# Will this change to a Trainium2 kernel pass its check?

The kernel runs 3 model parts in a row (ditxl, bertb, codegen350) on the 8 cores of one Trainium2 chip. It is written with Tile and Bass and kept as a source tree under src/, which a build step joins into one file. The check builds it, runs it in the instruction-level simulator with the race detector on, and compares the outputs with a reference. The source before the change passes.

## The change

~~~diff
--- a/src/bertb/layer.py
+++ b/src/bertb/layer.py
@@ -10,7 +10,6 @@
 DVE = "S0 S1 S2 T0 S3 T1 S4 T2 S5 T3 X0 T4 T5 X1"
 def run(c):
     loads.vectors(c)
-    loads.following(c)
     qkv.values_sp(c)
     loads.late(c)
     codegen.run(c)
@@ -30,8 +29,9 @@
     proj.pe(c)
     mlp.up_pe(c)
     mlp.down_pe(c)
+    prep.keys_pe(c, range(6))
     mlp.columns_pe(c)
-    prep.keys_pe(c, range(prep.FILLS))
+    prep.keys_pe(c, range(6, prep.FILLS))
     warm(c, 6, c.a["ck"][:, 0, :, :].rearrange("p h f -> p (h f)"), bank=6)
     preload(c, AF.Exp)
     for m in range(6):
--- a/src/bertb/loads.py
+++ b/src/bertb/loads.py
@@ -3,8 +3,8 @@
 from src.bertb.config import MY_T
 from src.bertb.plan import VECTORS
 from src.ditxl.loads import LOADS as BEFORE
-PARTS = {"up": 6, "q": 2, "k": 2, "v": 2, "o": 2, "next_up": 2, "next_down": 2, "down": 6}
-NAMES = [n for w in ("up", "q", "k", "v", "o", *VECTORS, "next_up", "next_down", "down") for n in (names(w, PARTS[w]) if w in PARTS else [w])]
+PARTS = {"up": 6, "q": 2, "k": 2, "v": 2, "o": 2, "down": 6}
+NAMES = [n for w in ("up", "q", "k", "v", "o", *VECTORS, "down") for n in (names(w, PARTS[w]) if w in PARTS else [w])]
 AT = {n: BEFORE + i for i, n in enumerate(NAMES)}
 LOADS = BEFORE + len(NAMES)
 KEYS = dict(zip(VECTORS, ("b_v", "b_o", "g_a", "b_a", "b_down", "g_m", "b_m")))
@@ -20,9 +20,6 @@
 def vectors(c):
     for n in VECTORS:
         issue(c, AT[n], c.a[n][:], c.x[f"bertb_{KEYS[n]}"][:].partition_broadcast(MY_T))
-def following(c):
-    for n in ("up", "down"):
-        issue_parts(c, AT, f"next_{n}", PARTS[f"next_{n}"], c.a[f"cw_{n}"][:], c.x[f"codegen350_w_{n}"][:, :].rearrange("(k p) c -> p k c", p=128))
 def late(c):
     c.sp.wait_ge(c.s.rx_k, PER_SEND)
     issue_parts(c, AT, "down", PARTS["down"], c.a["bw_down"][:], c.x["bertb_w_down"][:, :].rearrange("(k p) c -> p k c", p=128))
--- a/src/codegen350/attn.py
+++ b/src/codegen350/attn.py
@@ -65,7 +65,7 @@
 def back_pe(c):
     a, pe, s = c.a, c.pe, c.s
     pe.wait_ge(s.cs_dve, 4)
-    pe.wait_ge(s.cj_act, 1)
+    pe.wait_ge(s.cj_act, 2)
     for i in range(4):
         last = pe.transpose(back(c)[:, i, :], a["cp"][:, i].rearrange("p j b -> p (j b)"), a["id_b"][0:GROUPS, 0:GROUPS])
     last.then_inc(s.cv_pe, 1)
--- a/src/codegen350/layer.py
+++ b/src/codegen350/layer.py
@@ -17,12 +17,13 @@
     attn.values_pe(c)
     mlp.heads_pe(c)
     mlp.sum_pe(c)
+    qkv.rows(c, range(5, 8), True)
     qkv.act(c)
     mlp.up_act(c)
     preload(c, AF.Exp)
     attn.softmax_act(c)
     mlp.act(c)
-    qkv.rows_dve(c)
+    qkv.rows(c, range(5), False)
     qkv.dve(c)
     attn.softmax_dve(c)
     attn.values_dve(c)
--- a/src/codegen350/loads.py
+++ b/src/codegen350/loads.py
@@ -1,9 +1,9 @@
 from src.bertb.mlp import y_all
 from src.common.exchange import PER_SEND, PER_SHARED
-from src.common.stream import issue
+from src.common.stream import issue, issue_parts, names
 from src.bertb.loads import LOADS as BEFORE
 from src.codegen350.config import B, I, J
-NAMES = ["cos", "sin", "wq", "wk", "wv", "k0", "k1", "k2", "k3", "bd", "o0", "o1", "v0", "v1", "v2", "v3"]
+NAMES = ["cos", "sin", "wq", "wk", "wv", "k0", "k1", "k2", "k3", *names("up", 2), *names("down", 2), "bd", "o0", "o1", "v0", "v1", "v2", "v3"]
 AT = {n: BEFORE + i for i, n in enumerate(NAMES)}
 LOADS = BEFORE + len(NAMES)
 def cache(c, name, out, past):
@@ -18,6 +18,8 @@
     for i, n in enumerate("qkv"):
         issue(c, AT[f"w{n}"], a["cw"][:, i, :, :], x[f"codegen350_w_{n}"][:, :].rearrange("(k p) c -> p k c", p=128))
     cache(c, "k", a["ck"], x["codegen350_k_past"])
+    for n in ("up", "down"):
+        issue_parts(c, AT, n, 2, a[f"cw_{n}"][:], x[f"codegen350_w_{n}"][:, :].rearrange("(k p) c -> p k c", p=128))
     issue(c, AT["bd"], a["cbd"][:], x["codegen350_b_down"][:].partition_broadcast(B))
 def late(c):
     c.sp.wait_ge(c.s.bd_pe, 1)
--- a/src/codegen350/mlp.py
+++ b/src/codegen350/mlp.py
@@ -1,9 +1,8 @@
 from concourse import mybir
 from src.common import exchange
 from src.common.blocks import by_tiles
-from src.common.stream import landed
+from src.common.stream import landed, names
 from src.codegen350.config import B, COL_UP, D, HM, KT
-from src.bertb.loads import parts
 from src.codegen350.loads import AT
 AF, ALU = mybir.ActivationFunctionType, mybir.AluOpType
 WIDE = 512
@@ -11,8 +10,8 @@
 def at(n):
     return slice(WIDE * n, WIDE * n + WIDE)
 def up_pe(c):
-    for i in parts("next_up"):
-        c.pe.wait_ge(*landed(c, i))
+    for n in names("up", 2):
+        c.pe.wait_ge(*landed(c, AT[n]))
     c.pe.wait_ge(c.s.cj_dve, 1)
     outs = [c.a.bank(7)[:, B * m : B * m + B] for m in range(HM)]
     by_tiles(c.nc, outs, lambda m, k: c.a["cw_up"][:, k, 128 * m : 128 * m + 128], lambda m, k: c.a["chT"][:, k, :], KT).then_inc(c.s.cu_pe, 1)
@@ -29,8 +28,8 @@
         last = c.pool.tensor_tensor(c.a["cx"][:, lo:hi], c.a["crows"][:, src : src + hi - lo], c.a["cbd"][:, lo:hi], ALU.add)
     last.then_inc(c.s.cx_pool, 1)
 def down_pe(c):
-    for i in parts("next_down"):
-        c.pe.wait_ge(*landed(c, i))
+    for n in names("down", 2):
+        c.pe.wait_ge(*landed(c, AT[n]))
     c.pe.wait_ge(c.s.cu_act, 1)
     for n in (0, 1):
         for m in range(HM):
@@ -62,7 +61,7 @@
     v.tensor_copy(a["cslice"][:], a.bank(6)[0:B, 0:128]).then_inc(s.cd_dve, 1)
     v.wait_ge(s.cx_pool, 1)
     v.wait_ge(s.rx_sum, exchange.PER_SEND)
-    v.tensor_tensor(a["cy"][:], a["call"][:].rearrange("p r f -> p (r f)"), a["cx"][:], ALU.add).then_inc(s.cd_dve, 1)
+    result(c, v, 0)
 def send_parts(c):
     c.pool.wait_ge(c.s.cd_dve, 1)
     c.pool.wait_ge(c.s.cd_act, 1)
@@ -70,4 +69,9 @@
 def send_slice(c):
     c.pool.wait_ge(c.s.cd_dve, 2)
     exchange.gather(c, c.a["call"][:], c.a["cslice"][:], c.s.rx_sum)
+    c.pool.wait_ge(c.s.rx_sum, exchange.PER_SEND)
+    result(c, c.pool, 1)
+def result(c, engine, n):
+    total = c.a["call"][:].rearrange("p r f -> p (r f)")[:, at(n)]
+    engine.tensor_tensor(c.a["cy"][:, at(n)], total, c.a["cx"][:, at(n)], ALU.add)
 
--- a/src/codegen350/qkv.py
+++ b/src/codegen350/qkv.py
@@ -3,24 +3,30 @@
 from src.common.stream import landed
 from src.codegen350.config import B, COL_B, COL_G, HALF, J, KT, SCALE, XT
 from src.codegen350.loads import AT
-ALU = mybir.AluOpType
+ALU, AF = mybir.AluOpType, mybir.ActivationFunctionType
 def heads(ps):
     return ps[:, 0 : 2 * B].rearrange("p (h b) -> p h b", h=2)
 def by_block(ap):
     return ap.rearrange("p (j i) -> p j i", j=J)
-def rows_dve(c):
-    c.dve.wait_ge(c.s.rx_x3, PER_SEND)
-    for k in range(KT):
+def rows(c, ks, on_act):
+    engine = c.act if on_act else c.dve
+    engine.wait_ge(c.s.rx_x3, PER_SEND)
+    for k in ks:
         at = HALF * (k % XT)
         g, b = (c.a["cols"][:, col + k : col + k + 1] for col in (COL_G, COL_B))
-        last = c.dve.tensor_scalar(c.a["chT"][:, k, :].rearrange("p (r t) -> p r t", r=2), c.a["bxT3_all"][:, 6:8, at : at + HALF], g, b, op0=ALU.mult, op1=ALU.add)
-    last.then_inc(c.s.cj_dve, 1)
+        out, src = c.a["chT"][:, k, :].rearrange("p (r t) -> p r t", r=2), c.a["bxT3_all"][:, 6:8, at : at + HALF]
+        if on_act:
+            last = c.act.activation(out, src, AF.Identity, bias=b, scale=g)
+        else:
+            last = c.dve.tensor_scalar(out, src, g, b, op0=ALU.mult, op1=ALU.add)
+    last.then_inc(c.s.cj_act if on_act else c.s.cj_dve, 1)
 def pe(c):
     a, pe = c.a, c.pe
     pe.wait_ge(*landed(c, AT["wv"]))
     pe.wait_ge(c.s.ct_pool, 2)
     pe.wait_ge(c.s.ct_dve, 1)
     pe.wait_ge(c.s.cj_dve, 1)
+    pe.wait_ge(c.s.cj_act, 1)
     q, kn, vn = heads(a.bank(0)), a.bank(5)[:, 0:B], a.bank(6)[:, 0:B]
     for k in range(KT):
         for out, w, opens in (
--- a/src/ditxl/layer.py
+++ b/src/ditxl/layer.py
@@ -39,6 +39,7 @@
     mod.first_pe(c)
     mod.pack_pe(c)
     ln1.columns_pe(c)
+    qkv.warm_pe(c)
     steps(c, ATTN_PE, {"Q": qkv.pair_pe, "V": qkv.value_pe, "S": attn.scores_pe, "T": attn.turn_pe, "M": mod.second_pe, "X": attn.mix_pe})
     warm(c, 8, c.a["dw_qkv"][:, 0, :, :].rearrange("p w e -> p (w e)"))
     gates.pe(c, (6, 7, 0))
--- a/src/ditxl/qkv.py
+++ b/src/ditxl/qkv.py
@@ -1,4 +1,5 @@
 from concourse import mybir
+from src.common.blocks import warm
 from src.common.stream import landed
 from src.ditxl.config import CHUNK, COL_K, E, KT, MY_E, SCALE
 from src.ditxl.loads import AT
@@ -6,6 +7,11 @@
 PAIRS = (6, 4, 6, 6)
 def ones(c):
     c.pool.memset(c.a["dv"][:, :, :, E : E + 1], 1.0).then_inc(c.s.q_pool, 1)
+def warm_pe(c):
+    c.pe.wait_ge(c.s.m_dve, 3)
+    for n in ("wq", "wk", "wv"):
+        c.pe.wait_ge(*landed(c, AT[n]))
+    warm(c, 8, c.a["dw_qkv"][:, 0, :, :].rearrange("p w e -> p (w e)"))
 def pair_pe(c, n):
     h, which = divmod(n, 2)
     if n == 0:
~~~

## Review

The diff moves the codegen350 up and down weight loads, splits rows between two engines, splits the final addition and adds a warm-up in ditxl. How does src/codegen350/mlp.py order cy, call and cx across the engines before the change?

~~~text
$ cat -n src/codegen350/mlp.py | sed -n '1,72p'
1	from concourse import mybir
2	from src.common import exchange
3	from src.common.blocks import by_tiles
4	from src.common.stream import landed
5	from src.codegen350.config import B, COL_UP, D, HM, KT
6	from src.bertb.loads import parts
7	from src.codegen350.loads import AT
8	AF, ALU = mybir.ActivationFunctionType, mybir.AluOpType
9	WIDE = 512
10	PARTS = (2, 3)
11	def at(n):
12	    return slice(WIDE * n, WIDE * n + WIDE)
13	def up_pe(c):
14	    for i in parts("next_up"):
15	        c.pe.wait_ge(*landed(c, i))
16	    c.pe.wait_ge(c.s.cj_dve, 1)
17	    outs = [c.a.bank(7)[:, B * m : B * m + B] for m in range(HM)]
18	    by_tiles(c.nc, outs, lambda m, k: c.a["cw_up"][:, k, 128 * m : 128 * m + 128], lambda m, k: c.a["chT"][:, k, :], KT).then_inc(c.s.cu_pe, 1)
19	def up_act(c):
20	    c.act.wait_ge(c.s.cu_pe, 1)
21	    for m in range(HM):
22	        bias = c.a["cols"][:, COL_UP + m : COL_UP + m + 1]
23	        last = c.act.activation(c.a["chidT"][:, m, :], c.a.bank(7)[:, B * m : B * m + B], AF.Gelu_apprx_tanh, bias=bias)
24	    last.then_inc(c.s.cu_act, 1)
25	def rows_pool(c):
26	    c.pool.wait_ge(c.s.cx_in, 16)
27	    c.pool.wait_ge(*landed(c, AT["bd"]))
28	    for lo, hi, src in ((0, 768, 0), (768, 1024, 0)):
29	        last = c.pool.tensor_tensor(c.a["cx"][:, lo:hi], c.a["crows"][:, src : src + hi - lo], c.a["cbd"][:, lo:hi], ALU.add)
30	    last.then_inc(c.s.cx_pool, 1)
31	def down_pe(c):
32	    for i in parts("next_down"):
33	        c.pe.wait_ge(*landed(c, i))
34	    c.pe.wait_ge(c.s.cu_act, 1)
35	    for n in (0, 1):
36	        for m in range(HM):
37	            c.pe.matmul(c.a.bank(PARTS[n])[0:B, :], c.a["chidT"][:, m, :], c.a["cw_down"][:, m, at(n)], start=m == 0, stop=False)
38	def heads_pe(c):
39	    for n in ("o0", "o1"):
40	        c.pe.wait_ge(*landed(c, AT[n]))
41	    c.pe.wait_ge(c.s.cv_dve, 3)
42	    for n in (0, 1):
43	        for h in (0, 1):
44	            last = c.pe.matmul(c.a.bank(PARTS[n])[0:B, :], c.a["cmixT"][:, h, :], c.a["cw_o"][:, h, at(n)], start=False, stop=h == 1)
45	        last.then_inc(c.s.cd_pe, 1)
46	def sum_pe(c):
47	    c.pe.wait_ge(c.s.rx_part, exchange.PER_SEND)
48	    ps = c.a.bank(6)[0:B, 0:128]
49	    for r in range(8):
50	        last = c.pe.matmul(ps, c.a["id_b"][0:B, 0:B], c.a["crecv"][:, r, :], start=r == 0, stop=r == 7)
51	    last.then_inc(c.s.cd_pe, 1)
52	def half(c, n):
53	    return c.a["cpart"][:, 4 * n : 4 * n + 4, :].rearrange("p s f -> p (s f)"), c.a.bank(PARTS[n])[0:B, :]
54	def act(c):
55	    c.act.wait_ge(c.s.cd_pe, 2)
56	    c.act.copy(*half(c, 1)).then_inc(c.s.cd_act, 1)
57	def dve(c):
58	    a, v, s = c.a, c.dve, c.s
59	    v.wait_ge(s.cd_pe, 1)
60	    v.tensor_copy(*half(c, 0)).then_inc(s.cd_dve, 1)
61	    v.wait_ge(s.cd_pe, 3)
62	    v.tensor_copy(a["cslice"][:], a.bank(6)[0:B, 0:128]).then_inc(s.cd_dve, 1)
63	    v.wait_ge(s.cx_pool, 1)
64	    v.wait_ge(s.rx_sum, exchange.PER_SEND)
65	    v.tensor_tensor(a["cy"][:], a["call"][:].rearrange("p r f -> p (r f)"), a["cx"][:], ALU.add).then_inc(s.cd_dve, 1)
66	def send_parts(c):
67	    c.pool.wait_ge(c.s.cd_dve, 1)
68	    c.pool.wait_ge(c.s.cd_act, 1)
69	    exchange.all_to_all(c, c.a["crecv"][:], c.a["cpart"][:], c.s.rx_part)
70	def send_slice(c):
71	    c.pool.wait_ge(c.s.cd_dve, 2)
72	    exchange.gather(c, c.a["call"][:], c.a["cslice"][:], c.s.rx_sum)
~~~

Line 65 of mlp.py adds all of cy on DVE after cx_pool and rx_sum, with a third increment of cd_dve that the change drops; up_pe waits for the next_up loads and for cj_dve 1. In which order does codegen350/layer.py run the engines?

~~~text
$ cat -n src/codegen350/layer.py | sed -n '1,29p'
1	from concourse import mybir
2	from src.codegen350 import attn, loads, mlp, qkv
3	from src.common.blocks import preload
4	AF = mybir.ActivationFunctionType
5	SENDS = 17
6	def run(c):
7	    loads.rows(c)
8	    mlp.send_parts(c)
9	    mlp.rows_pool(c)
10	    mlp.send_slice(c)
11	    c.pool.wait_ge(c.s.tx, SENDS * c.pool.remote_dma_broadcast_local_sem_inc)
12	    qkv.pe(c)
13	    mlp.up_pe(c)
14	    attn.scores_pe(c)
15	    mlp.down_pe(c)
16	    attn.back_pe(c)
17	    attn.values_pe(c)
18	    mlp.heads_pe(c)
19	    mlp.sum_pe(c)
20	    qkv.act(c)
21	    mlp.up_act(c)
22	    preload(c, AF.Exp)
23	    attn.softmax_act(c)
24	    mlp.act(c)
25	    qkv.rows_dve(c)
26	    qkv.dve(c)
27	    attn.softmax_dve(c)
28	    attn.values_dve(c)
29	    mlp.dve(c)
~~~

Line 65 of mlp.py is the reader of call and cx on DVE, and the change gives half of it to Pool. PE runs qkv.pe before up_pe in codegen350/layer.py lines 12 and 13, so the chT wait of the former stands ahead. In which order does codegen350/qkv.py produce chT and wait for it, on PE, ACT and DVE?

~~~text
$ cat -n src/codegen350/qkv.py | sed -n '1,50p'
1	from concourse import mybir
2	from src.common.exchange import PER_SEND
3	from src.common.stream import landed
4	from src.codegen350.config import B, COL_B, COL_G, HALF, J, KT, SCALE, XT
5	from src.codegen350.loads import AT
6	ALU = mybir.AluOpType
7	def heads(ps):
8	    return ps[:, 0 : 2 * B].rearrange("p (h b) -> p h b", h=2)
9	def by_block(ap):
10	    return ap.rearrange("p (j i) -> p j i", j=J)
11	def rows_dve(c):
12	    c.dve.wait_ge(c.s.rx_x3, PER_SEND)
13	    for k in range(KT):
14	        at = HALF * (k % XT)
15	        g, b = (c.a["cols"][:, col + k : col + k + 1] for col in (COL_G, COL_B))
16	        last = c.dve.tensor_scalar(c.a["chT"][:, k, :].rearrange("p (r t) -> p r t", r=2), c.a["bxT3_all"][:, 6:8, at : at + HALF], g, b, op0=ALU.mult, op1=ALU.add)
17	    last.then_inc(c.s.cj_dve, 1)
18	def pe(c):
19	    a, pe = c.a, c.pe
20	    pe.wait_ge(*landed(c, AT["wv"]))
21	    pe.wait_ge(c.s.ct_pool, 2)
22	    pe.wait_ge(c.s.ct_dve, 1)
23	    pe.wait_ge(c.s.cj_dve, 1)
24	    q, kn, vn = heads(a.bank(0)), a.bank(5)[:, 0:B], a.bank(6)[:, 0:B]
25	    for k in range(KT):
26	        for out, w, opens in (
27	            (q[:, 0, :], a["cwq2"][:, 0, k, :], True),
28	            (kn, a["cw"][:, 1, k, :], True),
29	            (q[:, 1, :], a["cwq2"][:, 1, k, :], False),
30	            (vn, a["cw"][:, 2, k, :], True),
31	        ):
32	            last = pe.matmul(out, w, a["chT"][:, k, :], start=opens and k == 0, stop=k == KT - 1, skip_group_check=True)
33	    last.then_inc(c.s.cj_pe, 1)
34	def dve(c):
35	    a, v = c.a, c.dve
36	    q, kn = heads(a.bank(0)), a.bank(5)[:, 0:B]
37	    v.wait_ge(c.s.cj_pe, 1)
38	    v.wait_ge(c.s.ct_pool, 3)
39	    for s in (0, 1):
40	        at = slice(64 * s, 64 * s + 64)
41	        last = v.tensor_scalar(a["cqb"][at, :, :, :, s], q[at].rearrange("p h (j i) -> p h j i", j=J), SCALE, None, op0=ALU.mult)
42	    last.then_inc(c.s.cj_dve, 1)
43	    v.drain()
44	    for s in (0, 1):
45	        at = slice(64 * s, 64 * s + 64)
46	        last = v.tensor_tensor(a["cprod"][at, :, s, :], by_block(kn[at]), a["cqb"][at, s, :, :, s], ALU.mult)
47	    last.then_inc(c.s.cj_dve, 1)
48	def act(c):
49	    c.act.wait_ge(c.s.cj_pe, 1)
50	    c.act.copy(c.a["cvn"][:], c.a.bank(6)[:, 0:B]).then_inc(c.s.cj_act, 1)
~~~

codegen350/qkv.py lines 17, 42, 47 and 50 show cj_dve and cj_act set on one engine each. Who else, in the whole of src/, names cj_act, cj_dve, cd_dve, cd_act, rx_sum or rx_x3?

~~~text
$ grep -rnE 'cj_act|cj_dve|cd_dve|cd_act|rx_sum|rx_x3|rx_part|cx_pool|cx_in|\by\b.*"cy"|"cy"' src
src/schedule.py:26:    nc.sync.dma_start(out=outs[2][:, :], in_=a["cy"][:])
src/bertb/mlp.py:65:    exchange.gather(c, a["bxT3_all"][:], a["bxT3"][:], s.rx_x3)
src/bertb/mlp.py:66:    g.wait_ge(s.rx_x3, exchange.PER_SEND)
src/codegen350/mlp.py:16:    c.pe.wait_ge(c.s.cj_dve, 1)
src/codegen350/mlp.py:26:    c.pool.wait_ge(c.s.cx_in, 16)
src/codegen350/mlp.py:30:    last.then_inc(c.s.cx_pool, 1)
src/codegen350/mlp.py:47:    c.pe.wait_ge(c.s.rx_part, exchange.PER_SEND)
src/codegen350/mlp.py:56:    c.act.copy(*half(c, 1)).then_inc(c.s.cd_act, 1)
src/codegen350/mlp.py:60:    v.tensor_copy(*half(c, 0)).then_inc(s.cd_dve, 1)
src/codegen350/mlp.py:62:    v.tensor_copy(a["cslice"][:], a.bank(6)[0:B, 0:128]).then_inc(s.cd_dve, 1)
src/codegen350/mlp.py:63:    v.wait_ge(s.cx_pool, 1)
src/codegen350/mlp.py:64:    v.wait_ge(s.rx_sum, exchange.PER_SEND)
src/codegen350/mlp.py:65:    v.tensor_tensor(a["cy"][:], a["call"][:].rearrange("p r f -> p (r f)"), a["cx"][:], ALU.add).then_inc(s.cd_dve, 1)
src/codegen350/mlp.py:67:    c.pool.wait_ge(c.s.cd_dve, 1)
src/codegen350/mlp.py:68:    c.pool.wait_ge(c.s.cd_act, 1)
src/codegen350/mlp.py:69:    exchange.all_to_all(c, c.a["crecv"][:], c.a["cpart"][:], c.s.rx_part)
src/codegen350/mlp.py:71:    c.pool.wait_ge(c.s.cd_dve, 2)
src/codegen350/mlp.py:72:    exchange.gather(c, c.a["call"][:], c.a["cslice"][:], c.s.rx_sum)
src/codegen350/attn.py:18:    pe.wait_ge(c.s.cj_dve, 2)
src/codegen350/attn.py:23:    pe.wait_ge(c.s.cj_dve, 3)
src/codegen350/attn.py:68:    pe.wait_ge(s.cj_act, 1)
src/codegen350/plan.py:17:        ("cx", (B, D), F32), ("cy", (B, D), BF),
src/codegen350/loads.py:24:    c.sp.wait_ge(c.s.rx_x3, PER_SEND)
src/codegen350/loads.py:31:    c.sp.dma_start(out=c.a["crows"][:], in_=y_all(c)[288:384, :]).then_inc(c.s.cx_in, 16)
src/codegen350/qkv.py:12:    c.dve.wait_ge(c.s.rx_x3, PER_SEND)
src/codegen350/qkv.py:17:    last.then_inc(c.s.cj_dve, 1)
src/codegen350/qkv.py:23:    pe.wait_ge(c.s.cj_dve, 1)
src/codegen350/qkv.py:42:    last.then_inc(c.s.cj_dve, 1)
src/codegen350/qkv.py:47:    last.then_inc(c.s.cj_dve, 1)
src/codegen350/qkv.py:50:    c.act.copy(c.a["cvn"][:], c.a.bank(6)[:, 0:B]).then_inc(c.s.cj_act, 1)
~~~

cd_dve 3 has no waiter, and cx_pool is awaited only by DVE at codegen350/mlp.py line 63. The change also moves part of the key preparation ahead of mlp.columns_pe on PE. In which order does bertb/layer.py issue its phases on each engine and on SP?

~~~text
$ cat -n src/bertb/layer.py | sed -n '1,48p'
1	from concourse import mybir
2	from src.common.blocks import preload, warm
3	from src.common.order import steps
4	from src.bertb import attn, loads, mlp, proj, qkv
5	from src.codegen350 import loads as codegen, prep
6	from src.ditxl import mlp as ditxl
7	AF = mybir.ActivationFunctionType
8	SENDS = 15
9	PE = "S0 S1 S2 S3 T0 S4 T1 S5 T2 X0 T3 T4 T5 X1"
10	DVE = "S0 S1 S2 T0 S3 T1 S4 T2 S5 T3 X0 T4 T5 X1"
11	def run(c):
12	    loads.vectors(c)
13	    loads.following(c)
14	    qkv.values_sp(c)
15	    loads.late(c)
16	    codegen.run(c)
17	    codegen.late(c)
18	    qkv.pool(c)
19	    ditxl.y_send(c)
20	    qkv.residual(c)
21	    proj.pool(c)
22	    prep.turn(c, c.pool, 0, c.s.ct_pool)
23	    prep.twice(c)
24	    mlp.pool(c)
25	    c.pool.wait_ge(c.s.tx, SENDS * c.pool.remote_dma_broadcast_local_sem_inc)
26	    prep.clear(c)
27	    qkv.pe(c)
28	    warm(c, 8, c.a["bw_qkv"][:, 0, 0, 0:512])
29	    steps(c, PE, {"S": attn.scores_pe, "T": attn.turn_pe, "X": attn.mix_pe})
30	    proj.pe(c)
31	    mlp.up_pe(c)
32	    mlp.down_pe(c)
33	    mlp.columns_pe(c)
34	    prep.keys_pe(c, range(prep.FILLS))
35	    warm(c, 6, c.a["ck"][:, 0, :, :].rearrange("p h f -> p (h f)"), bank=6)
36	    preload(c, AF.Exp)
37	    for m in range(6):
38	        attn.exp_act(c, m)
39	    preload(c, AF.Gelu_apprx_tanh)
40	    mlp.up_act(c)
41	    prep.keys_out(c, (0, 1, 2, 3, 4, 5, 6, 8, 10))
42	    qkv.dve(c)
43	    steps(c, DVE, {"S": attn.max_dve, "T": attn.turn_dve, "X": attn.mix_dve})
44	    proj.dve(c)
45	    mlp.up_dve(c)
46	    prep.turn(c, c.dve, 1, c.s.ct_dve)
47	    mlp.dve(c)
48	    prep.keys_out(c, prep.ON_DVE)
~~~

prep.keys_pe is split by the change into range(6) and range(6, FILLS). Which banks, semaphores and waits does codegen350/prep.py use for each fill?

~~~text
$ cat -n src/codegen350/prep.py | sed -n '1,52p'
1	from concourse import mybir
2	from src.common.blocks import transposes
3	from src.common.stream import landed
4	from src.codegen350.config import I, J, TURNED
5	from src.codegen350.loads import AT
6	ALU = mybir.AluOpType
7	FILLS = TURNED // 8
8	BANKS = (1, 2, 3, 4)
9	ON_DVE = (7, 9, 11)
10	def turn(c, engine, which, sem):
11	    a = c.a
12	    for n in ("cos", "sin", "wk" if which else "wq"):
13	        engine.wait_ge(*landed(c, AT[n]))
14	    engine.wait_ge(c.s.bu_pe, 3)
15	    w = a["cw"][:, which].rearrange("p k (h e) -> p (k h) e", h=2)[:, :, 0:32].rearrange("p n (i two) -> p n i two", two=2)
16	    even, odd = w[:, :, :, 0], w[:, :, :, 1]
17	    cos, sin = (a[t][:].unsqueeze(1).to_broadcast([128, 16, 16]) for t in ("ccos", "csin"))
18	    t = a["crot"][:, :, 16 * which : 16 * which + 16]
19	    for i, (x, y) in enumerate(((even, cos), (odd, sin), (odd, cos), (even, sin))):
20	        engine.tensor_tensor(t[:, i], x, y, ALU.mult)
21	    engine.drain()
22	    engine.tensor_tensor(even, t[:, 0], t[:, 1], ALU.subtract)
23	    engine.tensor_tensor(odd, t[:, 2], t[:, 3], ALU.add).then_inc(sem, 1)
24	def twice(c):
25	    c.pool.drain()
26	    for h in (0, 1):
27	        for s in (0, 1):
28	            last = c.pool.tensor_copy(c.a["cwq2"][:, h, :, 64 * s : 64 * s + 64], c.a["cw"][:, 0, :, 64 * h : 64 * h + 64])
29	    last.then_inc(c.s.ct_pool, 1)
30	def clear(c):
31	    for t in ("cqb", "cpb", "cprod"):
32	        last = c.pool.memset(c.a[t][:], 0.0)
33	    last.then_inc(c.s.ct_pool, 1)
34	def done_with(c, n):
35	    return (c.s.ck_dve, ON_DVE.index(n) + 1) if n in ON_DVE else (c.s.ck_act, n + 1 - sum(m < n for m in ON_DVE))
36	def keys_pe(c, fills):
37	    for n in fills:
38	        if n == 0:
39	            for j in range(J):
40	                c.pe.wait_ge(*landed(c, AT[f"k{j}"]))
41	            c.pe.wait_ge(c.s.bu_act, 3)
42	        if n >= 4:
43	            c.pe.wait_ge(*done_with(c, n - 4))
44	        units = [divmod(u, 2) for u in range(8 * n, 8 * n + 8)]
45	        ins = [c.a["ck"][:, g % I, g // I, 128 * pair : 128 * pair + 128] for g, pair in units]
46	        transposes(c.nc, c.a.bank16(BANKS[n % 4]), ins, c.a["id_b"]).then_inc(c.s.ck_pe, 1)
47	def keys_out(c, fills):
48	    for n in fills:
49	        on_dve = n in ON_DVE
50	        (c.dve if on_dve else c.act).wait_ge(c.s.ck_pe, n + 1)
51	        out = c.a["ckT"][:, 8 * n : 8 * n + 8, :].rearrange("p g s -> p (g s)")
52	        (c.dve.tensor_copy if on_dve else c.act.copy)(out, c.a.bank16(BANKS[n % 4])).then_inc(c.s.ck_dve if on_dve else c.s.ck_act, 1)
~~~

bertb/mlp.py holds down_pe and columns_pe, between which the first key fills now stand. Which banks and semaphores do they use and what do they wait for?

~~~text
$ cat -n src/bertb/mlp.py | sed -n '1,69p'
1	from concourse import mybir
2	from src.common import exchange, norms
3	from src.common.arena import BF
4	from src.common.blocks import by_tiles, transposes
5	from src.common.stream import landed
6	from src.bertb import proj
7	from src.bertb.config import D, EPS, HM, KT, MY_T, T
8	from src.bertb.loads import AT, parts
9	ALU, AF = mybir.AluOpType, mybir.ActivationFunctionType
10	WIDE = 8 * MY_T
11	OUT = ((6, slice(0, MY_T)), (7, slice(64, 64 + MY_T)))
12	def up_pe(c):
13	    for i in parts("up"):
14	        c.pe.wait_ge(*landed(c, i))
15	    c.pe.wait_ge(c.s.bp_dve, 5)
16	    for i in range(3):
17	        outs = [c.a.bank(3 + i)[:, MY_T * m : MY_T * m + MY_T] for m in range(8)]
18	        w = lambda m, k: c.a["bw_up"][:, k, 128 * (8 * i + m) : 128 * (8 * i + m) + 128]
19	        by_tiles(c.nc, outs, w, lambda m, k: c.a["bx1T"][:, MY_T * k : MY_T * k + MY_T], KT).then_inc(c.s.bu_pe, 1)
20	def up_dve(c):
21	    for i in range(3):
22	        c.dve.wait_ge(c.s.bu_pe, i + 1)
23	        bias = c.a["cols2"][:, 8 * i : 8 * i + 8].unsqueeze(2).to_broadcast([128, 8, MY_T])
24	        ps = c.a.bank(3 + i)[:, 0:WIDE]
25	        c.dve.tensor_tensor(ps.rearrange("p (m t) -> p m t", m=8), ps.rearrange("p (m t) -> p m t", m=8), bias, ALU.add).then_inc(c.s.bu_dve, 1)
26	def up_act(c):
27	    for i in range(3):
28	        c.act.wait_ge(c.s.bu_dve, i + 1)
29	        c.act.activation(c.a["bhidT"][:, WIDE * i : WIDE * i + WIDE], c.a.bank(3 + i)[:, 0:WIDE], AF.Gelu_apprx_tanh).then_inc(c.s.bu_act, 1)
30	def down_pe(c):
31	    for i in parts("down"):
32	        c.pe.wait_ge(*landed(c, i))
33	    c.pe.wait_ge(c.s.bu_act, 3)
34	    lhsTs = [c.a["bhidT"][:, MY_T * m : MY_T * m + MY_T] for m in range(HM)]
35	    proj.two_chunks(c, lhsTs, [c.a["bw_down"][:, m, :] for m in range(HM)], OUT).then_inc(c.s.bd_pe, 1)
36	def columns_pe(c):
37	    c.pe.wait_ge(c.s.bd_dve, 4)
38	    ins = [c.a["bxn"][:, 128 * k : 128 * k + 128] for k in range(KT)]
39	    transposes(c.nc, c.a.bank16(0)[:, 0 : KT * MY_T], ins, c.a["id_b"]).then_inc(c.s.bd_pe, 1)
40	def dve(c):
41	    a, s, v = c.a, c.s, c.dve
42	    v.wait_ge(s.bd_pe, 1)
43	    v.wait_ge(s.b_pool, 4)
44	    proj.add_rows(c, OUT, s.bd_dve, 1)
45	    for n in ("bgm", "bbm"):
46	        v.wait_ge(*landed(c, AT[n]))
47	    v.drain()
48	    v.scalar_tensor_tensor(a["bt"][:], a["bx1"][:], a["bmv"][:, 0:1], a["bgm"][:], op0=ALU.subtract, op1=ALU.mult)
49	    v.wait_ge(s.b_pool, 5)
50	    v.drain()
51	    v.scalar_tensor_tensor(a["by"][:], a["bt"][:], a["brstd"][:], a["bbm"][:], op0=ALU.mult, op1=ALU.add).then_inc(s.bd_dve, 1)
52	    v.drain()
53	    norms.stats(c.nc, a["by"][:], 256, a["bst"][:], a["bmv"][:], again=(0,)).then_inc(s.bd_dve, 1)
54	    v.wait_ge(s.b_pool, 6)
55	    norms.shift_scale(c.nc, a["bxn"][:], a["by"][:], a["bmv"][:, 0:1], a["brstd"][:]).then_inc(s.bd_dve, 1)
56	    v.wait_ge(s.bd_pe, 2)
57	    v.tensor_copy(a["bxT3"][:], a.bank16(0)[:, 0 : KT * MY_T]).then_inc(s.bd_dve, 1)
58	def pool(c):
59	    a, s, g = c.a, c.s, c.pool
60	    g.wait_ge(s.bd_dve, 1)
61	    norms.rstd(c, a["brstd"][:], a["bmv"][:, 1:2], EPS).then_inc(s.b_pool, 1)
62	    g.wait_ge(s.bd_dve, 3)
63	    norms.rstd(c, a["brstd"][:], a["bmv"][:, 1:2], EPS).then_inc(s.b_pool, 1)
64	    g.wait_ge(s.bd_dve, 5)
65	    exchange.gather(c, a["bxT3_all"][:], a["bxT3"][:], s.rx_x3)
66	    g.wait_ge(s.rx_x3, exchange.PER_SEND)
67	    exchange.gather_rows(c, y_all(c)[:, :], a["by"][:], s.rx_y1)
68	def y_all(c):
69	    return c.a.dram("by_dram", (T, D), BF)
~~~

Those lines show fills on banks 1 to 4 and columns_pe on bank 0. Of the banks that bertb fills before the keys, those among 1 to 4 are written again by the first six fills, so what is read from them has to have been read by then. Which banks do the lines of bertb/proj.py write and read, and with which semaphores?

~~~text
$ cat -n src/bertb/proj.py | sed -n '1,68p'
1	from concourse import mybir
2	from src.common import norms
3	from src.common.blocks import transposes, warm
4	from src.common.stream import landed
5	from src.bertb.config import CHUNK, COL_BA, COL_GA, EPS, KT, MY_T
6	from src.bertb.loads import AT, parts
7	ALU = mybir.AluOpType
8	HALF = 3 * MY_T
9	OUT = ((7, slice(0, MY_T)), (0, slice(64, 64 + MY_T)))
10	def at(n):
11	    return slice(CHUNK * n, CHUNK * n + CHUNK)
12	def two_chunks(c, lhsTs, rhss, outs):
13	    n_k = len(lhsTs)
14	    for k, (l, r) in enumerate(zip(lhsTs, rhss)):
15	        for n in (0, 1):
16	            bank, rows = outs[n]
17	            last = c.pe.matmul(c.a.bank(bank)[rows, 0:CHUNK], l, r[:, at(n)], start=k == 0, stop=k == n_k - 1)
18	    return last
19	def pe(c):
20	    a, s = c.a, c.s
21	    for half in (0, 1):
22	        c.pe.wait_ge(s.bm_dve, half + 1)
23	        ins = [a["bmix"][:, 128 * k : 128 * k + 128] for k in range(3 * half, 3 * half + 3)]
24	        transposes(c.nc, a.bank16(5 + half)[:, 0:HALF], ins, a["id_b"]).then_inc(s.bp_pe, 1)
25	    for i in parts("o"):
26	        c.pe.wait_ge(*landed(c, i))
27	    c.pe.wait_ge(s.bp_dve, 2)
28	    lhsTs = [a["bmixT"][:, MY_T * k : MY_T * k + MY_T] for k in range(KT)]
29	    two_chunks(c, lhsTs, [a["bw_o"][:, k, :] for k in range(KT)], OUT).then_inc(s.bp_pe, 1)
30	    for i in parts("up"):
31	        c.pe.wait_ge(*landed(c, i))
32	    warm(c, 12, a["bw_up"][:, 0, 0:512], bank=2)
33	    c.pe.wait_ge(s.bp_dve, 4)
34	    transposes(c.nc, a.bank16(1)[:, 0 : KT * MY_T], [a["bxn"][:, 128 * k : 128 * k + 128] for k in range(KT)], a["id_b"]).then_inc(s.bp_pe, 1)
35	def add_rows(c, outs, sem, count):
36	    v, a = c.dve, c.a
37	    for n in (0, 1):
38	        bank, rows = outs[n]
39	        v.tensor_tensor(a["bx1"][:, at(n)], a.bank(bank)[rows, 0:CHUNK], a["bx1"][:, at(n)], ALU.add)
40	    v.drain()
41	    norms.stats(c.nc, a["bx1"][:], CHUNK, a["bst"][:], a["bmv"][:]).then_inc(sem, count)
42	def dve(c):
43	    a, s, v = c.a, c.s, c.dve
44	    for half in (0, 1):
45	        v.wait_ge(s.bp_pe, half + 1)
46	        v.tensor_copy(a["bmixT"][:, HALF * half : HALF * half + HALF], a.bank16(5 + half)[:, 0:HALF]).then_inc(s.bp_dve, 1)
47	    v.wait_ge(s.bp_pe, 3)
48	    v.wait_ge(s.b_pool, 2)
49	    add_rows(c, OUT, s.bp_dve, 1)
50	    v.wait_ge(s.b_pool, 3)
51	    norms.shift_scale(c.nc, a["bxn"][:], a["bx1"][:], a["bmv"][:, 0:1], a["brstd"][:]).then_inc(s.bp_dve, 1)
52	    v.wait_ge(s.bp_pe, 4)
53	    for k in range(KT):
54	        t = slice(MY_T * k, MY_T * k + MY_T)
55	        g, b = (a["cols"][:, col + k : col + k + 1] for col in (COL_GA, COL_BA))
56	        last = v.tensor_scalar(a["bx1T"][:, t], a.bank16(1)[:, t], g, b, op0=ALU.mult, op1=ALU.add)
57	    last.then_inc(s.bp_dve, 1)
58	def pool(c):
59	    g, a, s = c.pool, c.a, c.s
60	    g.wait_ge(s.bp_dve, 3)
61	    norms.rstd(c, a["brstd"][:], a["bmv"][:, 1:2], EPS).then_inc(s.b_pool, 1)
62	    g.wait_ge(s.bp_dve, 4)
63	    g.drain()
64	    norms.shift_scale_on(g, a["bx1"][:], a["bx1"][:], a["bmv"][:, 0:1], a["brstd"][:])
65	    for other, op in (("bga", ALU.mult), ("bt", ALU.add)):
66	        g.drain()
67	        last = g.tensor_tensor(a["bx1"][:], a["bx1"][:], a[other][:], op)
68	    last.then_inc(s.b_pool, 1)
~~~

The new Pool half of the addition reads cx, which rows_pool wrote on the same engine, with no drain between in the diff. The reads of cx on Pool stand after exchange.gather and a wait for rx_sum in send_slice. Which instructions does common/exchange.py put on Pool for a gather, and which semaphores do they carry?

~~~text
$ cat -n src/common/exchange.py | sed -n '1,10p'
1	PER_SEND = 16
2	PER_SHARED = 32
3	def send(c, out, src, rx, **how):
4	    return c.pool.remote_dma_broadcast_einops(out, src, rx, c.s.tx, **how)
5	def gather(c, out, src, rx):
6	    return send(c, out, src, rx, repeat="R p f -> S p R f")
7	def all_to_all(c, out, src, rx):
8	    return send(c, out, src, rx, rearrange="R p S f -> S p R f")
9	def gather_rows(c, out, src, rx):
10	    return send(c, out, src, rx, repeat="R p f -> S (R p) f")
~~~

exchange.gather is one call of remote_dma_broadcast_einops on Pool, given rx and c.s.tx. What do docs/ state about the race detector, a write that is still in flight on Pool, and a later read or send on that same engine?

~~~text
$ grep -rnE '[Rr]ace detector.*(drain|wait|engine|GpSimd|Pool)|(tile_critical).*(drain|wait|engine|sem)|drain\(\)|read-after-write' docs
(library or docs, not printed)
~~~

The docs listing pointed to engines/04-gpsimd-engine.md line 145, on unwaited pairs on Pool, and to 02-tile.md line 118: from one instruction to the next inside tc.tile_critical(), Tile puts no waits of its own. Does the Pool page count the write of cx followed by a read of cx, without a wait for cx_pool, as unordered?

~~~text
$ cat -n docs/trainium-docs/engines/04-gpsimd-engine.md | sed -n '108,158p'
(library or docs, not printed)
~~~

The Pool page, lines 133 to 145, says of raw Bass that a Q7 core can go on to the following Pool instruction while other cores still write the output of the current one, and that the detector reports the pair left without a wait when an instruction reads partitions that a different Q7 core wrote in the one just before. The decisive pair is cx: rows_pool writes it on Pool, the new result reads it on Pool, with cx_pool awaited only by DVE at codegen350/mlp.py line 63. Does the check report the cx pair?

## Verdict

1. The change moves half of the last addition from DVE to Pool. Before, DVE line 63 of codegen350/mlp.py waited for cx_pool, so cx was complete before line 65 read it.
2. Now Pool reads cx after rows_pool wrote it on Pool (lines 28 to 30), with no wait for cx_pool and no drain. Its waits between are cd_dve 2 and rx_sum. DVE raises cd_dve 2 at line 62, before its cx_pool wait; sum_pe's rx_part comes from send_parts, ahead of rows_pool. So neither value proves cx complete, unless the gather itself does; that was not shown and is the open point. The Pool page, lines 133 to 145, says of raw Bass that a Q7 core can go on to the following Pool instruction while other cores still write the output of the current one; the reported pair it describes reads partitions that a different Q7 core wrote in the instruction just before, so it does not name the cx pair itself. This risk weighs most.
3. Other hazards. chT: qkv.pe waits cj_dve and cj_act 1, and up_pe follows on PE; back_pe waits cj_act 2. Key fills: banks 1 to 4 were read before bp_dve 5 and bu_act 3; columns_pe uses bank 0; fills 0 to 5 wait for the loads k0 to k3 and for ACT (bu_act 3, ck_act 1 and 2), not for DVE's key copies, so no cycle is seen. cd_dve 3 has no waiter.
4. Outcome: likely a data race on cx.

Forecast: data race.

## The check

~~~text
tile_stack_ditxl_bertb_codegen350.py: 37 modules, 1655 lines
E   concourse.bass_interp.WorkerRaceCondition: Worker process crashed during simulation: 1 (exit code 1), 4 (exit code 1), 6 (exit code 1), 7 (exit code 1), 8 (exit code 1)
E   Worker 1 raised bass_rust.RaceCondition: Single-core race (core 0)
E   READ(timed_kernel/cx_2573) without proper synchronization with prior op WRITE(timed_kernel/cx_2573) which is Pool instruction #79, but this READ is only synchronized with Pool instructions through #78.
E   Prior Instruction I-2574 :  PL TensorTensor wait:S[k_load10]>=64 out=[dt.float32@timed_kernel/cx_2573_set:[[1024, 96], [1, 768]]] in=[dt.bfloat16@timed_kernel/crows_2564_set:[[768, 96], [1, 768]], dt.bfloat16@timed_kernel/cbd_1722_set:[[1024, 96], [1, 768]]] op=AluOpType.add  layer=timed_kernel
E   Current Instruction I-2582 :  PL TensorTensor wait:S[k_rx_sum]>=16 out=[dt.bfloat16@timed_kernel/cy_2581_set+512:[[1024, 96], [1, 512]]] in=[dt.float32@timed_kernel/call_2577_set+512:[[1024, 96], [1, 512]], dt.float32@timed_kernel/cx_2573_set+512:[[1024, 96], [1, 512]]] op=AluOpType.add  layer=timed_kernel
E   Prior WRITE AP: PhysicalAccessPattern(ap=[[1024, 96], [1, 768]], offset=0, dtype=dt.float32, dynamic_ap_info=None, memref='timed_kernel/cx_2573', memsetref='timed_kernel/cx_2573_set', shape_register=None, bass_ap=None)
E   Current READ AP: PhysicalAccessPattern(ap=[[1024, 96], [1, 512]], offset=512, dtype=dt.float32, dynamic_ap_info=None, memref='timed_kernel/cx_2573', memsetref='timed_kernel/cx_2573_set', shape_register=None, bass_ap=None)
E   Shadow view of prior WRITE:2453
E   Shadow view of current READ:2469
E   Prior Instruction Traceback:
E     File "test_sim_stack_ditxl_bertb_codegen350.py", line 1161, in test_tile_stack_ditxl_bertb_codegen350
E       _rtest()
E     File "test_sim_stack_ditxl_bertb_codegen350.py", line 867, in test_tile_stack_ditxl_bertb_codegen350
E       _ret = tile_stack_ditxl_bertb_codegen350_kernel(tc, ins, outs)
E     File "src/main.py:7, in tile_stack_ditxl_bertb_codegen350_kernel
E       schedule__program(tc, ins, outs)
E     File "src/schedule.py:24, in schedule__program
E       codegen350_layer__run(c)
E     File "src/codegen350/layer.py:9, in codegen350_layer__run
E       codegen350_mlp__rows_pool(c)
E     File "src/codegen350/mlp.py:28, in codegen350_mlp__rows_pool
E       last = c.pool.tensor_tensor(c.a["cx"][:, lo:hi], c.a["crows"][:, src : src + hi - lo], c.a["cbd"][:, lo:hi], codegen350_mlp__ALU.add)
E   Current Instruction Traceback:
E     File "test_sim_stack_ditxl_bertb_codegen350.py", line 1161, in test_tile_stack_ditxl_bertb_codegen350
E       _rtest()
E     File "test_sim_stack_ditxl_bertb_codegen350.py", line 867, in test_tile_stack_ditxl_bertb_codegen350
E       _ret = tile_stack_ditxl_bertb_codegen350_kernel(tc, ins, outs)
E     File "src/main.py:7, in tile_stack_ditxl_bertb_codegen350_kernel
E       schedule__program(tc, ins, outs)
E     File "src/schedule.py:24, in schedule__program
E       codegen350_layer__run(c)
E     File "src/codegen350/layer.py:10, in codegen350_layer__run
E       codegen350_mlp__send_slice(c)
E     File "src/codegen350/mlp.py:73, in codegen350_mlp__send_slice
E       codegen350_mlp__result(c, c.pool, 1)
E     File "src/codegen350/mlp.py:76, in codegen350_mlp__result
E       engine.tensor_tensor(c.a["cy"][:, codegen350_mlp__at(n)], total, c.a["cx"][:, codegen350_mlp__at(n)], codegen350_mlp__ALU.add)
E   caused by RuntimeError: in instruction I-2582: OpDebugInfo(OpDebugInfoData { op_name: None, tensorizer_id: None, filename: Some("tile_stack_ditxl_bertb_codegen350.py"), lineno: Some(1056), bass_funcname: Some("codegen350_mlp__result"), kernel_name: Some("test_tile_stack_ditxl_bertb_codegen350:timed_kernel"), 
E   (The other workers' errors are in this exception's `raised`, and on stderr.)
1 failed
~~~

## Finding the cause

The run answered yes: the detector names the READ of cx by I-2582, called from line 73, against the WRITE by I-2574, at line 28, and says Pool is covered through #78 while the write is #79. How do the changed lines of codegen350/mlp.py stand around result and send_slice, and does any of them wait for cx_pool on Pool?

~~~text
$ cat -n src/codegen350/mlp.py | sed -n '22,77p'
22	        last = c.act.activation(c.a["chidT"][:, m, :], c.a.bank(7)[:, B * m : B * m + B], AF.Gelu_apprx_tanh, bias=bias)
23	    last.then_inc(c.s.cu_act, 1)
24	def rows_pool(c):
25	    c.pool.wait_ge(c.s.cx_in, 16)
26	    c.pool.wait_ge(*landed(c, AT["bd"]))
27	    for lo, hi, src in ((0, 768, 0), (768, 1024, 0)):
28	        last = c.pool.tensor_tensor(c.a["cx"][:, lo:hi], c.a["crows"][:, src : src + hi - lo], c.a["cbd"][:, lo:hi], ALU.add)
29	    last.then_inc(c.s.cx_pool, 1)
30	def down_pe(c):
31	    for n in names("down", 2):
32	        c.pe.wait_ge(*landed(c, AT[n]))
33	    c.pe.wait_ge(c.s.cu_act, 1)
34	    for n in (0, 1):
35	        for m in range(HM):
36	            c.pe.matmul(c.a.bank(PARTS[n])[0:B, :], c.a["chidT"][:, m, :], c.a["cw_down"][:, m, at(n)], start=m == 0, stop=False)
37	def heads_pe(c):
38	    for n in ("o0", "o1"):
39	        c.pe.wait_ge(*landed(c, AT[n]))
40	    c.pe.wait_ge(c.s.cv_dve, 3)
41	    for n in (0, 1):
42	        for h in (0, 1):
43	            last = c.pe.matmul(c.a.bank(PARTS[n])[0:B, :], c.a["cmixT"][:, h, :], c.a["cw_o"][:, h, at(n)], start=False, stop=h == 1)
44	        last.then_inc(c.s.cd_pe, 1)
45	def sum_pe(c):
46	    c.pe.wait_ge(c.s.rx_part, exchange.PER_SEND)
47	    ps = c.a.bank(6)[0:B, 0:128]
48	    for r in range(8):
49	        last = c.pe.matmul(ps, c.a["id_b"][0:B, 0:B], c.a["crecv"][:, r, :], start=r == 0, stop=r == 7)
50	    last.then_inc(c.s.cd_pe, 1)
51	def half(c, n):
52	    return c.a["cpart"][:, 4 * n : 4 * n + 4, :].rearrange("p s f -> p (s f)"), c.a.bank(PARTS[n])[0:B, :]
53	def act(c):
54	    c.act.wait_ge(c.s.cd_pe, 2)
55	    c.act.copy(*half(c, 1)).then_inc(c.s.cd_act, 1)
56	def dve(c):
57	    a, v, s = c.a, c.dve, c.s
58	    v.wait_ge(s.cd_pe, 1)
59	    v.tensor_copy(*half(c, 0)).then_inc(s.cd_dve, 1)
60	    v.wait_ge(s.cd_pe, 3)
61	    v.tensor_copy(a["cslice"][:], a.bank(6)[0:B, 0:128]).then_inc(s.cd_dve, 1)
62	    v.wait_ge(s.cx_pool, 1)
63	    v.wait_ge(s.rx_sum, exchange.PER_SEND)
64	    result(c, v, 0)
65	def send_parts(c):
66	    c.pool.wait_ge(c.s.cd_dve, 1)
67	    c.pool.wait_ge(c.s.cd_act, 1)
68	    exchange.all_to_all(c, c.a["crecv"][:], c.a["cpart"][:], c.s.rx_part)
69	def send_slice(c):
70	    c.pool.wait_ge(c.s.cd_dve, 2)
71	    exchange.gather(c, c.a["call"][:], c.a["cslice"][:], c.s.rx_sum)
72	    c.pool.wait_ge(c.s.rx_sum, exchange.PER_SEND)
73	    result(c, c.pool, 1)
74	def result(c, engine, n):
75	    total = c.a["call"][:].rearrange("p r f -> p (r f)")[:, at(n)]
76	    engine.tensor_tensor(c.a["cy"][:, at(n)], total, c.a["cx"][:, at(n)], ALU.add)
~~~

The lines answered that no wait for cx_pool stands on Pool: send_slice, lines 69 to 73, waits for cd_dve and rx_sum, and line 62 gives the cx_pool wait to DVE. Does a wait for cx_pool on Pool, placed before the half addition, clear the reported pair and let the rest of the check pass?

The detector names READ of cx by I-2582, reached from line 73 of codegen350/mlp.py, against WRITE of cx by I-2574, line 28; Pool was known complete through #78 and the write is #79. rows_pool signals cx_pool at line 29, and DVE waits for it at line 62. The change gave the upper half of the addition to Pool through line 73 without that wait. In this run, program order on Pool did not count as completion of that write, and cd_dve 2 is raised at line 61, before the DVE wait for cx_pool, so it carries nothing about cx. The rx_sum wait did not cover the write either, as the run shows.

~~~diff
--- a/src/codegen350/mlp.py
+++ b/src/codegen350/mlp.py
@@ -69,6 +69,7 @@
 def send_slice(c):
     c.pool.wait_ge(c.s.cd_dve, 2)
     exchange.gather(c, c.a["call"][:], c.a["cslice"][:], c.s.rx_sum)
+    c.pool.wait_ge(c.s.cx_pool, 1)
     c.pool.wait_ge(c.s.rx_sum, exchange.PER_SEND)
     result(c, c.pool, 1)
 def result(c, engine, n):
~~~

The Pool read of cx is then ordered after both writes of rows_pool, as it is for DVE at line 62. cx_pool has its increment earlier on Pool, so the wait cannot block for ever. The check likely passes, with the Pool half of the addition kept.

~~~text
tile_stack_ditxl_bertb_codegen350.py: 37 modules, 1656 lines
Relative error of output 0 in the simulator: 2.482e-03
Relative error of output 1 in the simulator: 4.500e-03
Relative error of output 2 in the simulator: 6.049e-03
1 passed
~~~

## Why

In src/codegen350/mlp.py, rows_pool writes cx on Pool in two additions, and the second raises cx_pool. Before the change, DVE waited for cx_pool and then added call and cx into cy. The change gave the upper half of that addition to Pool, where send_slice waited for cd_dve and rx_sum but not for cx_pool. The run stopped with RaceCondition: the READ of cx by I-2582 was synchronized with Pool instructions only through #78, and the WRITE by I-2574 was #79. Adding only a Pool wait for cx_pool before the addition made the check pass, which isolates the missing wait.

In these runs, the cx addition failed where Pool read cx behind its own write without a wait for cx_pool, and held where each engine adding cx into cy waited for cx_pool first.

Read before the verdict: src/codegen350/mlp.py:1-72, src/codegen350/layer.py:1-29, src/codegen350/qkv.py:1-50, src/bertb/layer.py:1-48, src/codegen350/prep.py:1-52, src/bertb/mlp.py:1-69, src/bertb/proj.py:1-68, src/common/exchange.py:1-10, docs/trainium-docs/engines/04-gpsimd-engine.md:108-158.
